# Will this change to a Trainium2 kernel pass its check?

The kernel runs 3 model parts in a row (gptneo, yuan, nllbd) on the 8 cores of one Trainium2 chip. It is written with Tile and Bass and kept as a source tree under src/, which a build step joins into one file. The check builds it, runs it in the instruction-level simulator with the race detector on, and compares the outputs with a reference. The source before the change passes.

## The change

~~~diff
--- a/src/common/stream.py
+++ b/src/common/stream.py
@@ -9,7 +9,7 @@
         self.restart()
     def restart(self):
         self.counts = [0] * RING
-    def load(self, name, source, part=None, after=(), run=None, held=False):
+    def load(self, name, source, part=None, after=(), run=None):
         k, slot = self.k, self.turn % RING
         self.turn += 1
         sem = self.sems[slot]
@@ -20,7 +20,7 @@
         k.nc.sync.dma_start(out=part(tensor) if part else tensor[:], in_=source, max_dma_last_dim=run).then_inc(sem, 16)
         self.counts[slot] += 16
         point = Point(sem, self.counts[slot], k.section)
-        k.lists(point, *([] if held else [tensor]))
+        k.lists(point, tensor)
         return point
     def group(self, label, engine, loads):
         k, tensors = self.k, {}
--- a/src/nllbd/claim.py
+++ b/src/nllbd/claim.py
@@ -6,10 +6,6 @@
     k.act.wait(p)
     for n in ON_ACT:
         k.act.mark(k.nc.scalar.copy(out=_corner(k.sb(n)), in_=k.sb("eps")[:, 0:1]))
-def settle(k):
-    stat = k.sb("n_stat")
-    k.dve.mark(k.nc.vector.memset(stat[:, 30:31], 0.0))
-    k.act.mark(k.nc.scalar.copy(out=stat[:, 31:32], in_=k.sb("eps")[:, 0:1]))
 def _corner(tensor):
     flat = tensor[:] if len(tensor.shape) == 2 else tensor[:].rearrange("p a b -> p (a b)")
     return flat[:, 0:1]
--- a/src/nllbd/loads.py
+++ b/src/nllbd/loads.py
@@ -7,9 +7,9 @@
     return [k.stream.load("n_w" + n, k.ins["nllbd_w_" + n].rearrange("(p k) n -> p k n", k=TILES), after=after) for n in names]
 def _line(k, name, v):
     return k.stream.load(name, k.ins["nllbd_b_" + v].rearrange("(a n) -> a n", a=1))
-def _whole(k, name, v, n, held=False):
+def _whole(k, name, v, n):
     w = k.ins["nllbd_" + v].rearrange("(k p) n -> p k n", p=128)
-    return [k.stream.load(name, w[:, t, :], lambda x: x[:, t, :], held=held) for t in range(n)]
+    return [k.stream.load(name, w[:, t, :], lambda x: x[:, t, :]) for t in range(n)]
 def memory(k, after):
     k.sp.wait(*after)
     _whole(k, "n_mem", "mem", MEM_TILES)
@@ -17,11 +17,13 @@
 def self_weights(k, after):
     qkv = _tiled(k, ("q", "k", "v"), after)
     line = _line(k, "n_bo", "o")
-    return qkv, line, _whole(k, "n_wo", "w_o", TILES)
+    _whole(k, "n_wo", "w_o", TILES)
+    return qkv, line
 def cross_weights(k, after):
     q, = _tiled(k, ("cq",), after)
     line = _line(k, "n_bco", "co")
-    return q, line, _whole(k, "n_wco", "w_co", TILES)
+    _whole(k, "n_wco", "w_co", TILES)
+    return q, line
 def mlp_weights(k, after):
     up = k.stream.load("n_up", k.ins["nllbd_w_up"].rearrange("(p k) n -> p k n", k=TILES), after=after)
     return up, _whole(k, "n_down", "w_down", HIDDEN)
--- a/src/nllbd/residual.py
+++ b/src/nllbd/residual.py
@@ -15,10 +15,6 @@
     for c, out in enumerate(banks(k)):
         m = k.nc.tensor.matmul(out=out, lhsT=k.sb("ones")[:], rhs=k.sb(line)[:, c * 512:c * 512 + 512], start=False, stop=False, skip_group_check=True)
     k.ends(k.pe.mark(m), line)
-def hold(k, weights, landed, bank):
-    k.pe.wait(*landed)
-    w = k.sb(weights)
-    k.ends(k.pe.mark(k.nc.tensor.matmul(out=k.bank(bank)[:, 0:128], lhsT=w[:, 0, 0:128], rhs=w[:, 0, 0:128], start=True, stop=True)), weights)
 def add_projected(k, box, weights):
     mix, w, points = k.sb(box), k.sb(weights), []
     for c, out in enumerate(banks(k)):
--- a/src/schedule.py
+++ b/src/schedule.py
@@ -30,7 +30,7 @@
         h = g_norm.run(k, landed, spread, ident)
         k.table("gelu")
         hid, up_read = up.run(k, h, ups)
-        key_loads = [y_loads.cache(k, "k", c, (up_read,)) for c in range(AHEAD)]
+        key_loads = [y_loads.cache(k, "k", c, (up_read, downs[-1])) for c in range(AHEAD)]
         y_loads.weights(k)
         k.table("exp")
         vectors.spread_late(k, late, TURN_BANKS[0])
@@ -84,9 +84,8 @@
         memory.projected(k, memory_turned)
     x.gather(k.arena.peek("y1")[:], k.arena.peek("y_ys")[:])
     with k.stage("nllbd_self"):
-        claim.settle(k)
         ready = residual.add_first(k)
-        qkv, line, w_o = n_loads.self_weights(k, ready[:1])
+        qkv, line = n_loads.self_weights(k, ready[:1])
         tiles = rows.normed(k, residual.banks(k), "a", ready, 26)
         self_mix.mask(k)
         self_mix.run(k, *self_in.run(k, tiles, qkv))
@@ -94,9 +93,8 @@
         warm.run(k, WARM_BANK, 36)
     x.gather(k.arena.peek("mixa")[:], k.arena.peek("n_mt")[:])
     with k.stage("nllbd_cross"):
-        claim.settle(k)
         come, ready = residual.add_projected(k, "mixa", "n_wo")
-        q, line, w_co = n_loads.cross_weights(k, (come,))
+        q, line = n_loads.cross_weights(k, (come,))
         tiles = rows.normed(k, residual.banks(k), "c", ready)
         cross.run(k, tiles, q)
         residual.add_bias(k, "n_bco", line)
@@ -106,7 +104,6 @@
     with k.stage("yuan_rows"):
         finish.yuan(k)
     with k.stage("nllbd_mlp"):
-        claim.settle(k)
         come, ready = residual.add_projected(k, "mixc", "n_wco")
         w_up, w_down = n_loads.mlp_weights(k, (come,))
         tiles = rows.normed(k, residual.banks(k), "m", ready)
@@ -115,11 +112,9 @@
     nc.sync.dma_start(out=outs[1][:, :], in_=k.arena.peek("n_y1")[:])
     x.swap(k.arena.peek("parts1")[:], k.arena.peek("n_part")[:])
     with k.stage("nllbd_sum"):
-        claim.settle(k)
         finish.add_up(k)
     x.gather(k.arena.peek("y2")[:], k.arena.peek("n_ys")[:])
     with k.stage("nllbd_out"):
-        claim.settle(k)
         finish.out(k)
     for c, engine in enumerate((nc.sync, nc.scalar)):
         engine.dma_start(out=outs[2][:, c * 512:c * 512 + 512], in_=k.arena.peek(f"n_out{c}")[:])
~~~

## Review

The diff removes claim.settle, residual.hold and the held flag, and adds downs[-1] to the waits of the key loads in src/schedule.py. This look reads src/schedule.py around those hunks: in which order do stages, loads and gathers stand, and where are the weights loaded and used?

~~~text
$ cat -n src/schedule.py | sed -n '1,80p'
1	from src.common import consts, vectors, warm
2	from src.common.exchange import Exchange
3	from src.common.kernel import Kernel
4	from src.gptneo import down, loads as g_loads, norm as g_norm, plan as g_plan, reduce, up
5	from src.gptneo.config import TURN_BANKS
6	from src.nllbd.config import CQ_BANK, UP_BANKS, WARM_BANK
7	from src.nllbd import claim, cross, finish, loads as n_loads, memory, mlp, plan as n_plan, residual, rows, self_in, self_mix
8	from src.yuan import keys, loads as y_loads, norm as y_norm, out, plan as y_plan, project, rope, scores, soften, values
9	from src.yuan.config import AHEAD, CHUNKS, EARLY
10	def shards(cols, rows, vec):
11	    heads = (None, cols[1], None, None)
12	    return {**g_loads.shards(cols, rows, vec), **y_loads.shards(cols, heads), **n_loads.shards(cols, rows, vec)}
13	def run(tc, ins, outs, stack):
14	    k = Kernel(tc, ins, outs, stack)
15	    nc = tc.nc
16	    consts.place(k.arena)
17	    vectors.place(k.arena)
18	    g_plan.place(k.arena)
19	    y_plan.place(k.arena)
20	    n_plan.place(k.arena)
21	    x = Exchange(k, stack, ["parts0", "y0", "mix", "y1", "mixa", "mixc", "parts1", "y2"], 8)
22	    with k.stage("gptneo"):
23	        landed = g_loads.inputs(k)
24	        ups, downs = g_loads.weights(k)
25	        small = vectors.load_early(k)
26	        ident = consts.make(k)
27	        late = vectors.load_late(k)
28	        k.table("exp")
29	        spread = vectors.spread_early(k, small, ident, TURN_BANKS[1])
30	        h = g_norm.run(k, landed, spread, ident)
31	        k.table("gelu")
32	        hid, up_read = up.run(k, h, ups)
33	        key_loads = [y_loads.cache(k, "k", c, (up_read,)) for c in range(AHEAD)]
34	        y_loads.weights(k)
35	        k.table("exp")
36	        vectors.spread_late(k, late, TURN_BANKS[0])
37	        down.run(k, hid, downs)
38	    x.swap_rows(k.arena.peek("parts0")[:], k.arena.peek("g_part")[:])
39	    free, turned = {}, []
40	    with k.stage("yuan_keys"):
41	        landed = key_loads + [y_loads.cache(k, "k", c, ()) for c in range(AHEAD, CHUNKS)]
42	        for c in range(EARLY):
43	            turned.append(keys.turn_chunk(k, c, landed[c], free))
44	    with k.stage("gptneo_sum"):
45	        reduce.run(k)
46	    x.gather_rows(k.arena.peek("y0")[:], k.arena.peek("g_ys")[:])
47	    with k.stage("yuan"):
48	        for c in range(EARLY, AHEAD):
49	            turned.append(keys.turn_chunk(k, c, landed[c], free))
50	        warm.run(k, WARM_BANK, 48)
51	        tiles, root = y_norm.run(k)
52	        q = rope.rotated(k, 0, project.scaled(k, "q", project.product(k, "q", tiles), root))
53	        turned.append(keys.turn_chunk(k, AHEAD, landed[AHEAD], free))
54	        qt = rope.turned(k, q)
55	        key = rope.rotated(k, 2, project.scaled(k, "k", project.product(k, "k", tiles), root))
56	        new = rope.new_scores(k, key)
57	        emptied, kept = [], []
58	        for c in range(CHUNKS):
59	            if len(turned) < CHUNKS:
60	                turned.append(keys.turn_chunk(k, len(turned), landed[len(turned)], free))
61	            scored = scores.chunk(k, c, turned[c][0], qt, emptied, kept)
62	        landed = [y_loads.cache(k, "v", c, (turned[c][1],)) for c in range(CHUNKS)]
63	        s = soften.folded(k, kept[-1])
64	        projected = project.product(k, "v", tiles, emptied)
65	        normed, diag = soften.rows(k, s, new)
66	        v = project.scaled(k, "v", projected, root)
67	        k.pool.wait(projected)
68	        memory.clear(k)
69	        weights = soften.columns(k, normed)
70	        values.begin(k, v, diag)
71	        for c in range(CHUNKS):
72	            mixed = values.chunk(k, c, landed[c], weights)
73	            if c % values.HALF == values.HALF - 1:
74	                values.finish(k, c // values.HALF, mixed)
75	        y_loads.out_weights(k, mixed)
76	        n_loads.memory(k, (projected, s))
77	        warm.run(k, WARM_BANK, 44)
78	    x.gather(k.arena.peek("mix")[:], k.arena.peek("y_mt")[:].rearrange("e h t -> e (h t)"))
79	    with k.stage("yuan_out"):
80	        claim.run(k)
~~~

Lines 80 and before show claim.run in stage yuan_out and key loads given up_read at line 33; whether the weights are guarded was not shown. This look, following k.stage, k.lists and k.ends from the diff, reads src/common/kernel.py: what do stage, lists and ends do?

~~~text
$ cat -n src/common/kernel.py | sed -n '1,75p'
1	from contextlib import contextmanager
2	from src.common.arena import Arena
3	from src.common.banks import Banks
4	from src.common.lane import Lane
5	from src.common.stream import Stream
6	class Kernel:
7	    def __init__(self, tc, ins, outs, stack):
8	        nc = tc.nc
9	        self.tc, self.nc, self.ins, self.outs = tc, nc, ins, outs
10	        self.arena, self.banks = Arena(nc, stack), Banks(nc)
11	        self.sb, self.bank, self.half = self.arena.__getitem__, self.banks.floats, self.banks.halves
12	        self.pe, self.act = Lane(tc, "pe", nc.tensor), Lane(tc, "act", nc.scalar)
13	        self.dve, self.pool = Lane(tc, "dve", nc.vector), Lane(tc, "pool", nc.gpsimd)
14	        self.sp = Lane(tc, "sp", nc.sync)
15	        self.lanes = [self.pe, self.act, self.dve, self.pool, self.sp]
16	        self.section, self.done = 0, None
17	        self.stream = Stream(self)
18	        self.tables = {"exp": "natural_log_exp_and_others", "gelu": "gelu_apprx_tanh_and_others"}
19	    def lists(self, point, *tensors):
20	        self.done.setdefault((point.sem, point.value), []).extend(t[:] for t in tensors)
21	    def ends(self, point, *names):
22	        self.named.update(names)
23	        self.lists(point, *(self.arena.peek(n) for n in names))
24	    def set_apart(self):
25	        if (self.dve.sem, self.dve.count) in self.done:
26	            self.dve.mark(self.nc.vector.memset(self.sb("pad")[:, 0:1], 0.0))
27	        if (self.act.sem, self.act.count) in self.done:
28	            self.act.mark(self.nc.scalar.copy(out=self.sb("pad")[:, 1:2], in_=self.sb("eps")[:, 0:1]))
29	    def table(self, which):
30	        self.nc.scalar.preload_act_table_set(self.tables[which])
31	    @contextmanager
32	    def stage(self, name):
33	        self.section += 1
34	        self.done, self.named = {}, set()
35	        for lane in self.lanes:
36	            lane.restart(self.section)
37	        self.stream.restart()
38	        self.arena.used.clear()
39	        self.banks.used.clear()
40	        with self.tc.tile_critical(name=name, done=self.done):
41	            yield
42	            self.set_apart()
43	            last = [(lane.sem, lane.count) for lane in self.lanes if lane.count]
44	            used = [self.arena.peek(n) for n in sorted(self.arena.used - self.named)] + [self.banks.banks[i] for i in sorted(self.banks.used)]
45	            for key in last:
46	                self.done.setdefault(key, []).extend(t[:] for t in used)
~~~

Lines 32-46 show that a stage restarts each Lane and the stream, then hands done, keyed by semaphore and value, to tile_critical; tiles used but not named, and the banks used, are listed at the last count of each lane that has a mark. Following Lane from line 12, this look reads src/common/lane.py: how are counts, marks and waits kept, and which sections does a wait skip?

~~~text
$ cat -n src/common/lane.py | sed -n '1,45p'
1	from typing import NamedTuple
2	class Point(NamedTuple):
3	    sem: object
4	    value: int
5	    section: int
6	class Lane:
7	    def __init__(self, tc, name, engine):
8	        self.engine, self.sem = engine, tc.alloc_semaphore(name)
9	        self.section, self.count, self.seen = 0, 0, {}
10	    def restart(self, section):
11	        self.section, self.count, self.seen = section, 0, {}
12	    def mark(self, instruction):
13	        instruction.then_inc(self.sem, 1)
14	        self.count += 1
15	        return Point(self.sem, self.count, self.section)
16	    def wait(self, *points):
17	        for p in points:
18	            if p is not None and p.section == self.section and self.seen.get(p.sem.num, 0) < p.value:
19	                self.engine.wait_ge(p.sem, p.value)
20	                self.seen[p.sem.num] = p.value
~~~

Kernel lines 19-46 build done from points and lane counts, and Lane.wait skips a point of another section. Following the hunk in src/common/stream.py, this look reads that whole file: how does load take a ring semaphore, wait for its predecessor and list its tensor, and what did held suppress?

~~~text
$ cat -n src/common/stream.py | sed -n '1,50p'
1	from src.common.lane import Point
2	RING = 12
3	class Stream:
4	    def __init__(self, k):
5	        self.k = k
6	        self.sems = [k.tc.alloc_semaphore(f"load{i}") for i in range(RING)]
7	        self.groups = {}
8	        self.turn = 0
9	        self.restart()
10	    def restart(self):
11	        self.counts = [0] * RING
12	    def load(self, name, source, part=None, after=(), run=None, held=False):
13	        k, slot = self.k, self.turn % RING
14	        self.turn += 1
15	        sem = self.sems[slot]
16	        if self.counts[slot]:
17	            k.sp.wait(Point(sem, self.counts[slot], k.section))
18	        k.sp.wait(*after)
19	        tensor = k.arena.peek(name)
20	        k.nc.sync.dma_start(out=part(tensor) if part else tensor[:], in_=source, max_dma_last_dim=run).then_inc(sem, 16)
21	        self.counts[slot] += 16
22	        point = Point(sem, self.counts[slot], k.section)
23	        k.lists(point, *([] if held else [tensor]))
24	        return point
25	    def group(self, label, engine, loads):
26	        k, tensors = self.k, {}
27	        sem = self.groups[label] = k.tc.alloc_semaphore(label)
28	        for name, part, source in loads:
29	            t = tensors.setdefault(name, k.arena.peek(name))
30	            engine.dma_start(out=part(t), in_=source).then_inc(sem, 16)
31	        point = Point(sem, 16 * len(loads), k.section)
32	        k.lists(point, *tensors.values())
33	        return point
~~~

The lines of src/schedule.py stop at line 80, so the rest of the stages was not shown. Following the hunks at lines 84-122, this look reads on: what stands at the head of each nllbd stage, and where are w_o, w_co and w_down used after their loads?

~~~text
$ cat -n src/schedule.py | sed -n '78,130p'
78	    x.gather(k.arena.peek("mix")[:], k.arena.peek("y_mt")[:].rearrange("e h t -> e (h t)"))
79	    with k.stage("yuan_out"):
80	        claim.run(k)
81	        out.run(k)
82	        memory_turned = memory.turned(k)
83	        residual.begin(k)
84	        memory.projected(k, memory_turned)
85	    x.gather(k.arena.peek("y1")[:], k.arena.peek("y_ys")[:])
86	    with k.stage("nllbd_self"):
87	        claim.settle(k)
88	        ready = residual.add_first(k)
89	        qkv, line, w_o = n_loads.self_weights(k, ready[:1])
90	        tiles = rows.normed(k, residual.banks(k), "a", ready, 26)
91	        self_mix.mask(k)
92	        self_mix.run(k, *self_in.run(k, tiles, qkv))
93	        residual.add_bias(k, "n_bo", line)
94	        warm.run(k, WARM_BANK, 36)
95	    x.gather(k.arena.peek("mixa")[:], k.arena.peek("n_mt")[:])
96	    with k.stage("nllbd_cross"):
97	        claim.settle(k)
98	        come, ready = residual.add_projected(k, "mixa", "n_wo")
99	        q, line, w_co = n_loads.cross_weights(k, (come,))
100	        tiles = rows.normed(k, residual.banks(k), "c", ready)
101	        cross.run(k, tiles, q)
102	        residual.add_bias(k, "n_bco", line)
103	        warm.run(k, CQ_BANK, 24)
104	    nc.sync.dma_start(out=outs[0][:, :], in_=k.arena.peek("y0")[:])
105	    x.gather(k.arena.peek("mixc")[:], k.arena.peek("n_mt")[:])
106	    with k.stage("yuan_rows"):
107	        finish.yuan(k)
108	    with k.stage("nllbd_mlp"):
109	        claim.settle(k)
110	        come, ready = residual.add_projected(k, "mixc", "n_wco")
111	        w_up, w_down = n_loads.mlp_weights(k, (come,))
112	        tiles = rows.normed(k, residual.banks(k), "m", ready)
113	        mlp.down(k, mlp.up(k, tiles, w_up), w_down)
114	        warm.run(k, UP_BANKS[0], 16)
115	    nc.sync.dma_start(out=outs[1][:, :], in_=k.arena.peek("n_y1")[:])
116	    x.swap(k.arena.peek("parts1")[:], k.arena.peek("n_part")[:])
117	    with k.stage("nllbd_sum"):
118	        claim.settle(k)
119	        finish.add_up(k)
120	    x.gather(k.arena.peek("y2")[:], k.arena.peek("n_ys")[:])
121	    with k.stage("nllbd_out"):
122	        claim.settle(k)
123	        finish.out(k)
124	    for c, engine in enumerate((nc.sync, nc.scalar)):
125	        engine.dma_start(out=outs[2][:, c * 512:c * 512 + 512], in_=k.arena.peek(f"n_out{c}")[:])
~~~

The hunk in src/nllbd/residual.py deletes hold, while the rest of add_projected and of the file was not shown. This look reads that file: which engines read n_wo and n_wco in add_projected, on which waits, and which names does it pass to k.ends?

~~~text
$ cat -n src/nllbd/residual.py | sed -n '1,50p'
1	from src.nllbd.config import ROW_BANKS, TILES
2	def banks(k):
3	    return [k.bank(b) for b in ROW_BANKS]
4	def begin(k):
5	    for c, out in enumerate(banks(k)):
6	        k.nc.tensor.matmul(out=out, lhsT=k.sb("ident")[:], rhs=k.sb("y0")[:, c * 512:c * 512 + 512], start=True, stop=False, skip_group_check=True)
7	def add_first(k):
8	    points = []
9	    for c, out in enumerate(banks(k)):
10	        more = k.sb("y1")[:, 2 * c:2 * c + 2, :].rearrange("p r f -> p (r f)")
11	        points.append(k.pe.mark(k.nc.tensor.matmul(out=out, lhsT=k.sb("ident")[:], rhs=more, start=False, stop=False, skip_group_check=True)))
12	    return points
13	def add_bias(k, line, landed=None):
14	    k.pe.wait(landed)
15	    for c, out in enumerate(banks(k)):
16	        m = k.nc.tensor.matmul(out=out, lhsT=k.sb("ones")[:], rhs=k.sb(line)[:, c * 512:c * 512 + 512], start=False, stop=False, skip_group_check=True)
17	    k.ends(k.pe.mark(m), line)
18	def hold(k, weights, landed, bank):
19	    k.pe.wait(*landed)
20	    w = k.sb(weights)
21	    k.ends(k.pe.mark(k.nc.tensor.matmul(out=k.bank(bank)[:, 0:128], lhsT=w[:, 0, 0:128], rhs=w[:, 0, 0:128], start=True, stop=True)), weights)
22	def add_projected(k, box, weights):
23	    mix, w, points = k.sb(box), k.sb(weights), []
24	    for c, out in enumerate(banks(k)):
25	        for t in range(TILES):
26	            if c == 0 and t == 1:
27	                come = k.pe.mark(m)
28	            m = k.nc.tensor.matmul(out=out, lhsT=mix[:, t, :], rhs=w[:, t, c * 512:c * 512 + 512], start=False, stop=t == TILES - 1, skip_group_check=True)
29	        points.append(k.pe.mark(m))
30	    k.ends(points[-1], weights)
31	    return come, points
~~~

Residual lines 22-31 read n_wo and n_wco with no wait of their own, and hold has no caller in the lines of src/schedule.py read so far; stream lines 19-24 list a load's tensor unless held is set. Following tile_critical from src/common/kernel.py line 40: where does the library treat done?

~~~text
$ grep -rnE 'tile_critical|critical_done|done=|\bdone\b' lib/concourse
(library or docs, not printed)
~~~

Schedule line 24 takes downs from g_loads.weights, and the lines read do not show what it holds. This look lists across src: who calls hold, passes held, names n_wo, n_wco, n_stat, pad or claim, and defines the down and up loads of gptneo?

~~~text
$ grep -rnE 'hold\(|held|n_wo|n_wco|n_stat|"pad"|claim|n_mem"|n_down|downs|stream\.load|stream\.group|_whole|n_bo|n_bco' src
src/gptneo/loads.py:6:    return [k.stream.load("g_x", x[:, c * 1024:c * 1024 + 1024], lambda t: t[:, c * 1024:c * 1024 + 1024]) for c in range(2)]
src/gptneo/loads.py:10:    ups = [k.stream.load("g_up", up[:, c:c + UP_CHUNK, :], lambda t: t[:, c:c + UP_CHUNK, :]) for c in range(0, TILES, UP_CHUNK)]
src/gptneo/loads.py:11:    downs = [k.stream.load("g_down", down[:, m, :], lambda t: t[:, m, :]) for m in range(HIDDEN)]
src/gptneo/loads.py:12:    return ups, downs
src/nllbd/self_mix.py:13:    ready = soft.rows(k, [s[:, i * 128:i * 128 + 128] for i in range(2)], [e[:, i, 0:128] for i in range(2)], pr, k.sb("n_stat")[:, 24:28], [point],
src/nllbd/cross.py:20:    ready = soft.rows(k, s, [e[:, i, :] for i in range(2)], [p[:, i, :] for i in range(2)], k.sb("n_stat")[:, 24:28], ready)
src/nllbd/mlp.py:27:    nc, hid, w, part = k.nc, k.sb("n_hid"), k.sb("n_down"), k.sb("n_part")
src/nllbd/mlp.py:35:    k.ends(p, "n_down")
src/nllbd/rows.py:6:    xn, h, stat = k.sb("n_xn"), k.sb("n_h"), k.sb("n_stat")
src/nllbd/claim.py:1:ON_DVE = ("n_stat", "n_xn", "n_h", "n_q", "n_p", "n_pt", "n_mt", "n_hid", "n_part", "n_ys", "n_out0", "n_out1")
src/nllbd/claim.py:10:    stat = k.sb("n_stat")
src/nllbd/plan.py:4:    arena.plan("keys", 0, *((f"n_w{n}", [128, 8, 128], BF) for n in ("q", "k", "v", "cq", "ck", "cv")), ("n_wo", [128, 8, 1024], BF),
src/nllbd/plan.py:5:               ("n_wco", [128, 8, 1024], BF), ("n_up", [128, 8, 512], BF), ("n_down", [128, 4, 1024], BF), ("n_bo", [1, 1024], BF), ("n_bco", [1, 1024], BF))
src/nllbd/plan.py:6:    arena.plan("near", 0, ("n_mem", [128, 3, 1024], BF), ("n_memt", [128, 8, 384], BF), ("n_ck", [128, 2, 384], BF), ("n_cv", [128, 3, 2, 128], BF),
src/nllbd/plan.py:10:               ("n_out0", [128, 512], BF), ("n_out1", [128, 512], BF), ("n_y1", [128, 2048], BF), ("n_stat", [128, 32], F32))
src/nllbd/memory.py:6:    mem, memt, points = k.sb("n_mem"), k.sb("n_memt"), []
src/nllbd/memory.py:11:    k.ends(p, "n_mem")
src/nllbd/loads.py:7:    return [k.stream.load("n_w" + n, k.ins["nllbd_w_" + n].rearrange("(p k) n -> p k n", k=TILES), after=after) for n in names]
src/nllbd/loads.py:9:    return k.stream.load(name, k.ins["nllbd_b_" + v].rearrange("(a n) -> a n", a=1))
src/nllbd/loads.py:10:def _whole(k, name, v, n, held=False):
src/nllbd/loads.py:12:    return [k.stream.load(name, w[:, t, :], lambda x: x[:, t, :], held=held) for t in range(n)]
src/nllbd/loads.py:15:    _whole(k, "n_mem", "mem", MEM_TILES)
src/nllbd/loads.py:19:    line = _line(k, "n_bo", "o")
src/nllbd/loads.py:20:    return qkv, line, _whole(k, "n_wo", "w_o", TILES)
src/nllbd/loads.py:23:    line = _line(k, "n_bco", "co")
src/nllbd/loads.py:24:    return q, line, _whole(k, "n_wco", "w_co", TILES)
src/nllbd/loads.py:26:    up = k.stream.load("n_up", k.ins["nllbd_w_up"].rearrange("(p k) n -> p k n", k=TILES), after=after)
src/nllbd/loads.py:27:    return up, _whole(k, "n_down", "w_down", HIDDEN)
src/nllbd/residual.py:18:def hold(k, weights, landed, bank):
src/schedule.py:7:from src.nllbd import claim, cross, finish, loads as n_loads, memory, mlp, plan as n_plan, residual, rows, self_in, self_mix
src/schedule.py:24:        ups, downs = g_loads.weights(k)
src/schedule.py:37:        down.run(k, hid, downs)
src/schedule.py:80:        claim.run(k)
src/schedule.py:87:        claim.settle(k)
src/schedule.py:93:        residual.add_bias(k, "n_bo", line)
src/schedule.py:97:        claim.settle(k)
src/schedule.py:98:        come, ready = residual.add_projected(k, "mixa", "n_wo")
src/schedule.py:102:        residual.add_bias(k, "n_bco", line)
src/schedule.py:109:        claim.settle(k)
src/schedule.py:110:        come, ready = residual.add_projected(k, "mixc", "n_wco")
(54 lines in all)
~~~

The src grep shows hold only at src/nllbd/residual.py line 18 and no caller with held=True, so both are dead code; the lib grep points to lib/concourse/tile_rust.pyi lines 849-854 for done. This look reads there: what does tile_critical do with done keys, and may a body lack marks on an engine?

~~~text
$ cat -n lib/concourse/tile_rust.pyi | sed -n '845,920p'
(library or docs, not printed)
~~~

The stub lines 849-855 give the signature of tile_critical alone and no treatment of done or of engines without marks. Following the same name into docs: what does the guide say about done keys and tiles whose entries are listed at several points?

~~~text
$ grep -rnE 'tile_critical.*(done|semaphore|engine|wait|clear)|done=|`done`' docs
(library or docs, not printed)
~~~

The grep pointed to docs/trainium-docs/programming-models/02-tile.md lines 135-160: with done=, values count from the section's entry, a tile that stands at more than one key counts as done with when all of those keys have been reached, and Tile shares the ordering with the kernel. This look reads there: what must the body itself order, and where do entry waits go?

~~~text
$ cat -n docs/trainium-docs/programming-models/02-tile.md | sed -n '116,172p'
(library or docs, not printed)
~~~

The guide says that with done= an instruction of the body is held by Tile for prior work on each tensor it touches, that in-body order is the kernel's, and that listed values must be true. Left open are n_stat columns 30 and 31 and stages whose last lane counts came from settle alone: which lines of src/nllbd index stat, mark DVE or Act, or touch the boxes of finish?

~~~text
$ grep -rnE 'stat\[|n_stat|(dve|act)\.mark|def (yuan|add_up|out|normed)\b|parts1|"y2"|n_out|n_ys' src/nllbd
src/nllbd/self_in.py:6:    return k.dve.mark(k.nc.vector.tensor_scalar(out=k.sb("n_q")[:], in0=source, scalar1=bias(k, name), scalar2=SCALE, op0=OP.add, op1=OP.mult))
src/nllbd/self_in.py:24:    kp = (act.mark(nc.scalar.activation(out=kp[0:64, 0, :], in_=banks[1][0:64], func=FN.Identity, bias=b[0:64], scale=1.0)),
src/nllbd/self_in.py:25:          k.dve.mark(nc.vector.tensor_scalar(out=kp[64:128, 1, :], in0=banks[1][64:128], scalar1=b[64:128], scalar2=None, op0=OP.add)))
src/nllbd/self_in.py:29:        vp = k.dve.mark(nc.vector.tensor_copy(out=k.sb("n_vp")[:, i, own], in_=banks[2][:, own]))
src/nllbd/mixing.py:21:    k.ends(k.dve.mark(nc.vector.tensor_scalar(out=k.sb("n_mt")[:], in0=out, scalar1=bias(k, name), scalar2=None, op0=OP.add)), "n_mt")
src/nllbd/self_mix.py:13:    ready = soft.rows(k, [s[:, i * 128:i * 128 + 128] for i in range(2)], [e[:, i, 0:128] for i in range(2)], pr, k.sb("n_stat")[:, 24:28], [point],
src/nllbd/cross.py:20:    ready = soft.rows(k, s, [e[:, i, :] for i in range(2)], [p[:, i, :] for i in range(2)], k.sb("n_stat")[:, 24:28], ready)
src/nllbd/mlp.py:20:                    points.append(k.act.mark(nc.scalar.activation(out=hid[:, j, :], in_=source, func=FN.Relu, bias=bj, scale=1.0)))
src/nllbd/mlp.py:23:                    points.append(k.dve.mark(nc.vector.tensor_scalar(out=hid[:, j, :], in0=source, scalar1=bj, scalar2=0.0, op0=OP.add, op1=OP.max)))
src/nllbd/rows.py:5:def normed(k, pieces, which, ready, warmth=16):
src/nllbd/rows.py:6:    xn, h, stat = k.sb("n_xn"), k.sb("n_h"), k.sb("n_stat")
src/nllbd/claim.py:1:ON_DVE = ("n_stat", "n_xn", "n_h", "n_q", "n_p", "n_pt", "n_mt", "n_hid", "n_part", "n_ys", "n_out0", "n_out1")
src/nllbd/claim.py:5:        p = k.dve.mark(k.nc.vector.memset(_corner(k.sb(n)), 0.0))
src/nllbd/claim.py:8:        k.act.mark(k.nc.scalar.copy(out=_corner(k.sb(n)), in_=k.sb("eps")[:, 0:1]))
src/nllbd/claim.py:10:    stat = k.sb("n_stat")
src/nllbd/claim.py:11:    k.dve.mark(k.nc.vector.memset(stat[:, 30:31], 0.0))
src/nllbd/claim.py:12:    k.act.mark(k.nc.scalar.copy(out=stat[:, 31:32], in_=k.sb("eps")[:, 0:1]))
src/nllbd/plan.py:9:               ("n_pt", [128, 6, 128], BF), ("n_mt", [128, 128], BF), ("n_hid", [128, 4, 128], BF), ("n_part", [128, 8, 128], BF), ("n_ys", [128, 128], BF),
src/nllbd/plan.py:10:               ("n_out0", [128, 512], BF), ("n_out1", [128, 512], BF), ("n_y1", [128, 2048], BF), ("n_stat", [128, 32], F32))
src/nllbd/plan.py:11:    arena.plan("mail", 16 * KB, ("mixa", [128, 8, 128], BF), ("mixc", [128, 8, 128], BF), ("parts1", [128, 8, 128], BF), ("y2", [128, 8, 128], BF))
src/nllbd/memory.py:27:    k.dve.mark(nc.vector.tensor_scalar(out=ck[0:64, 0, :], in0=out[0:64], scalar1=b[0:64], scalar2=None, op0=OP.add))
src/nllbd/memory.py:29:    k.act.mark(nc.scalar.activation(out=ck[64:128, 1, :], in_=out[64:128], func=FN.Identity, bias=b[64:128], scale=1.0))
src/nllbd/memory.py:40:        k.dve.mark(nc.vector.tensor_copy(out=k.sb("n_cv")[:, :, i, own], in_=out[:, :, own]))
src/nllbd/finish.py:5:def yuan(k):
src/nllbd/finish.py:8:def add_up(k):
src/nllbd/finish.py:10:    p = sums.add_parts(k, total, "parts1", 128, [(k.sb("ones")[:], k.sb("n_bd")[:])])
src/nllbd/finish.py:11:    evac.copy(k, k.dve, k.sb("n_ys")[:], total, p)
src/nllbd/finish.py:12:def out(k):
src/nllbd/finish.py:14:        y = k.sb("y2")[:, 4 * c:4 * c + 4, :].rearrange("p r f -> p (r f)")
src/nllbd/finish.py:15:        p = k.dve.mark(k.nc.vector.tensor_tensor(out=k.sb(f"n_out{c}")[:], in0=x, in1=y, op=OP.add))
src/nllbd/finish.py:16:        k.ends(p, f"n_out{c}")
~~~

The grep over src/nllbd showed 31 lines: brackets follow the bare name stat at src/nllbd/claim.py lines 11 and 12 alone, self_mix and cross take n_stat[:, 24:28], finish.out marks DVE at line 15, and add_up hands DVE to evac.copy. It did not show how the row norm's helper uses n_stat, nor the body of evac.copy; both stay open. Does the changed kernel pass the check?

## Verdict

1. The change drops held, hold, two return values and claim.settle, and adds downs[-1] to the key loads. The src grep shows no caller of hold and no held=True, so n_wo and n_wco are listed at their load points as before. 2. Weights: self_weights issues 3 + 1 loads plus one per tile (plan line 4 gives 8 tiles), 12 on RING = 12. The next stage's matmuls read n_wo; the guide says that with done= code after the section that hinges on what the body did with a listed tile is held until the listed value is reached, and until all of them are where the tile stands at several keys. add_projected ends it at points[-1], after its last read. This point is closed. 3. Key loads: stream line 18 makes SP wait for downs[-1], a load issued at schedule line 24, before the wait. Stream line 17 makes a reuse of its slot wait for the earlier count, so later increments cannot stand in, and the load needs nothing behind that wait. Deadlock and semaphore race are likely closed; the body of y_loads.cache was not read. 4. Done counts: settle marked DVE and Act once each at a stage's head. Without it, kernel line 43 skips a lane with count 0. finish.out marks DVE at line 15 and ends that point, so set_apart adds a DVE mark. add_up likely marks DVE in evac.copy, unread: open, low weight. 5. The weightiest risk is a reader of n_stat columns 30 and 31, or an order that settle gave. With done=, the guide has Tile hold an instruction of a body for prior work on each tensor it touches, and leaves the order inside the body to the kernel; no bracketed reader appears in src/nllbd, but the norm helper is unread: open, likely harmless. The kernel likely passes.

Forecast: passes.

## The check

~~~text
tile_stack_gptneo_yuan_nllbd.py: 48 modules, 1138 lines
Relative error of output 0 in the simulator: 2.825e-03
Relative error of output 1 in the simulator: 4.173e-03
Relative error of output 2 in the simulator: 6.447e-03
1 passed
~~~

## What the pass rests on

The run answered that the changed kernel passes, with relative errors of 2.825e-03, 4.173e-03 and 6.447e-03 and no race report. With hold gone for good, the matmuls on n_wo in add_projected (src/nllbd/residual.py lines 22-31 before the change) rest on the done entries of its slice loads, as they have no wait of their own. Does the run fail, and with which message, if the entries of all slices but the first list no tile?

The done entries that stream.load makes for n_wo let Tile hold the matmuls of add_projected, in the stage after the loads, until each slice has landed. The helper hold, which the change removes, had no caller, so these entries carried the order before the change too. The patch empties the entries of the slices after the first and keeps their semaphores listed. PE should then wait for the first slice alone and read the others beside their DMA writes, which the race detector should report as a data race.

~~~diff
--- a/src/nllbd/loads.py
+++ b/src/nllbd/loads.py
@@ -17,7 +17,8 @@
 def self_weights(k, after):
     qkv = _tiled(k, ("q", "k", "v"), after)
     line = _line(k, "n_bo", "o")
-    _whole(k, "n_wo", "w_o", TILES)
+    for p in _whole(k, "n_wo", "w_o", TILES)[1:]:
+        k.done[(p.sem, p.value)] = []
     return qkv, line
 def cross_weights(k, after):
     q, = _tiled(k, ("cq",), after)
~~~

The build likely succeeds, and the simulator likely stops with a RaceCondition between a DMA write of a later n_wo slice and a PE matmul of add_projected in nllbd_cross.

~~~text
tile_stack_gptneo_yuan_nllbd.py: 48 modules, 1139 lines
E   concourse.bass_interp.WorkerRaceCondition: Worker process crashed during simulation: 1 (exit code 1), 2 (exit code 1), 3 (exit code 1), 4 (exit code 1), 6 (exit code 1), 7 (exit code 1), 8 (exit code 1)
E   Worker 1 raised bass_rust.RaceCondition: Single-core race (core 0)
E   READ(timed_kernel/n_wo_170) without proper synchronization with prior op WRITE(timed_kernel/n_wo_170) that updates load7 to 80, but this READ only waited on load7 >= 64. The prior op is SDMA packets on HWDGE queue of SP (qSPDynamicHW) engines 0,1,2,3,4,5,6,7,8,9,10,11,12,13,14,15 (#55 on engine 0).
E   Prior Instruction I-2122 :  SP DMACopy wait:S[load7]>=64 out=[dt.bfloat16@timed_kernel/n_wo_170_set+1024:[[8192, 128], [1, 1024]]] in=[dt.bfloat16@nllbd_w_o_set+131072:[[1024, 128], [1, 1024]]] queue=qSPDynamicHW mode=Copy oob_is_err=True cce_op=AluOpType.bypass single_packet=False ant_dge_precooked=True  update:S[load7]+=16 layer=timed_kernel
E   Current Instruction I-2347 :  PE Matmult out=[dt.float32@bank0_set:[[512, 128], [1, 512]]] in=[dt.bfloat16@timed_kernel/n_wo_170_set+1024:[[8192, 128], [1, 512]], dt.bfloat16@timed_kernel/mixa_196_set+128:[[1024, 128], [1, 128]]] start_tensor_calc=False stop_tensor_calc=False tile_size=(128, 128) tile_position=(0, 0)  layer=timed_kernel
E   Prior WRITE AP: PhysicalAccessPattern(ap=[[8192, 128], [1, 1024]], offset=1024, dtype=dt.bfloat16, dynamic_ap_info=None, memref='timed_kernel/n_wo_170', memsetref='timed_kernel/n_wo_170_set', shape_register=None, bass_ap=None)
E   Current READ AP: PhysicalAccessPattern(ap=[[8192, 128], [1, 512]], offset=1024, dtype=dt.bfloat16, dynamic_ap_info=None, memref='timed_kernel/n_wo_170', memsetref='timed_kernel/n_wo_170_set', shape_register=None, bass_ap=None)
E   Shadow view of prior WRITE:395
E   Shadow view of current READ:1693
E   Prior Instruction Traceback:
E     File "test_sim_stack_gptneo_yuan_nllbd.py", line 1161, in test_tile_stack_gptneo_yuan_nllbd
E       _rtest()
E     File "test_sim_stack_gptneo_yuan_nllbd.py", line 867, in test_tile_stack_gptneo_yuan_nllbd
E       _ret = tile_stack_gptneo_yuan_nllbd_kernel(tc, ins, outs)
E     File "src/main.py:9, in tile_stack_gptneo_yuan_nllbd_kernel
E       schedule__run(tc, ins, outs, stack)
E     File "src/schedule.py:88, in schedule__run
E       qkv, line = nllbd_loads__self_weights(k, ready[:1])
E     File "src/nllbd/loads.py:20, in nllbd_loads__self_weights
E       for p in nllbd_loads___whole(k, "n_wo", "w_o", nllbd_config__TILES)[1:]:
E     File "src/nllbd/loads.py:12, in nllbd_loads___whole
E       return [k.stream.load(name, w[:, t, :], lambda x: x[:, t, :]) for t in range(n)]
E     File "src/common/stream.py:20, in load
E       k.nc.sync.dma_start(out=part(tensor) if part else tensor[:], in_=source, max_dma_last_dim=run).then_inc(sem, 16)
E   Current Instruction Traceback:
E     File "test_sim_stack_gptneo_yuan_nllbd.py", line 1161, in test_tile_stack_gptneo_yuan_nllbd
E       _rtest()
E     File "test_sim_stack_gptneo_yuan_nllbd.py", line 867, in test_tile_stack_gptneo_yuan_nllbd
E       _ret = tile_stack_gptneo_yuan_nllbd_kernel(tc, ins, outs)
E     File "src/main.py:9, in tile_stack_gptneo_yuan_nllbd_kernel
E       schedule__run(tc, ins, outs, stack)
E     File "src/schedule.py:96, in schedule__run
E       come, ready = nllbd_residual__add_projected(k, "mixa", "n_wo")
E     File "src/nllbd/residual.py:24, in nllbd_residual__add_projected
E       m = k.nc.tensor.matmul(out=out, lhsT=mix[:, t, :], rhs=w[:, t, c * 512:c * 512 + 512], start=False, stop=t == nllbd_config__TILES - 1, skip_group_check=True)
E   caused by RuntimeError: in instruction I-2347: OpDebugInfo(OpDebugInfoData { op_name: None, tensorizer_id: None, filename: Some("tile_stack_gptneo_yuan_nllbd.py"), lineno: Some(594), bass_funcname: Some("nllbd_residual__add_projected"), kernel_name: Some("test_tile_stack_gptneo_yuan_nllbd:timed_kernel"), 
E   (The other workers' errors are in this exception's `raised`, and on stderr.)
1 failed
~~~

## Why

The changed kernel passed. One order under that pass comes from src/common/stream.py: load lists its tensor in done at each load's point, so n_wo, loaded slice by slice in nllbd_self, stands at every slice's load. add_projected in nllbd_cross reads n_wo without a wait of its own. With the entries of all slices but the first emptied, worker 1 raised RaceCondition: a PE matmul read the second slice having only waited for load7 >= 64, while that slice's DMA raises load7 to 80. Before the change held was False there, so the same entries stood. The runs do not isolate the removal of claim.settle or the added wait on downs[-1]. Where each slice's load listed n_wo, the kernel passed; where only the first slice's load did, a matmul raced with a later slice's DMA.

Read before the verdict: src/schedule.py:1-80, src/common/kernel.py:1-75, src/common/lane.py:1-45, src/common/stream.py:1-50, src/schedule.py:78-130, src/nllbd/residual.py:1-50, lib/concourse/tile_rust.pyi:845-920, docs/trainium-docs/programming-models/02-tile.md:116-172.
